# Will this change to a Trainium2 kernel pass its check?

The kernel runs 3 model parts in a row (ast, sdxl, stablelm) on the 8 cores of one Trainium2 chip. It is written with Tile and Bass and kept as a source tree under src/, which a build step joins into one file. The check builds it, runs it in the instruction-level simulator with the race detector on, and compares the outputs with a reference. The source before the change passes.

## The change

~~~diff
--- a/src/ast/attention.py
+++ b/src/ast/attention.py
@@ -2,11 +2,9 @@
 from src.common import norm, selfattention
 from src.common.env import BF16, F32, P, TOK
 from src.common.headsplit import HALF
-def run(env, i, x, stats, cols, late, rows, bias, loads, waiting):
+def run(env, i, x, stats, cols, late, rows, bias, waiting):
     mem, w = env.mem, {n: env.ins["ast_w_" + n][i] for n in ("q", "k", "v", "o", "up", "down")}
     own, weights = selfattention.load(env, SPLIT, KT, w["q"], w["k"], w["v"]), {}
-    if loads:
-        loads()
     hT = mem.tile("hT", [P, 2, KT, HALF], BF16)
     norm.to_features(env, x, D, stats, EPS, lambda: cols["g_a"], lambda: cols["b_a"], hT[:].rearrange("p a k t -> p k a t"), busy=9 if i else 4)
     bias.ready()
@@ -14,7 +12,7 @@
         weights["o"] = env.stream.load(w["o"], O_CUTS, run=1)
         weights["up"] = env.stream.load(w["up"], UP_CUTS[: EARLY[i]])
     x, stats = selfattention.run(
-        env, SPLIT, hT, x, KT, own, weights, mem.tile("x_mid", [TOK, D], F32), rows["o"], busy=(12, 10)[i], bias=bias, bias_v=lambda: late["b_v"], loads=(load,), waiting=waiting)
+        env, SPLIT, hT, x, KT, own, weights, mem.tile("x_mid", [TOK, D], F32), rows["o"], busy=(12, 20)[i], bias=bias, bias_v=lambda: late["b_v"], loads=(load,), waiting=waiting)
     weights["up"].pieces += env.stream.load(w["up"], UP_CUTS[EARLY[i] :]).pieces
     weights["down"] = env.stream.load(w["down"], DOWN_CUTS, run=1)
     return x, stats, weights
--- a/src/ast/layer.py
+++ b/src/ast/layer.py
@@ -40,9 +40,9 @@
         self.early, self.late = Layered(vectors.early, i), Layered(vectors.late, i)
         self.rows = {n[2:]: row[i] for n, row in vectors.rows.items()}
         self.bias = Biases(vectors, i)
-    def attention(self, x, stats, loads=None, waiting=None):
+    def attention(self, x, stats, waiting=None):
         self.env.mem.scope = self.scope
-        return attention.run(self.env, self.i, x, stats, self.early, self.late, self.rows, self.bias, loads, waiting)
+        return attention.run(self.env, self.i, x, stats, self.early, self.late, self.rows, self.bias, waiting)
     def ffn(self, x, stats, weights, out, again=None):
         self.env.mem.scope = self.scope
         return ffn.run(self.env, self.i, x, stats, weights, self.late, self.rows, out, again)
--- a/src/common/norm.py
+++ b/src/common/norm.py
@@ -20,19 +20,21 @@
         nc.scalar.activation(rstd[:], mv[:, 1:2], ACT.Ln, bias=env.epsilon(eps, self.t))
         nc.scalar.activation(rstd[:], rstd[:], ACT.Exp, scale=-0.5)
         return mv[:, 0:1], rstd[:]
-def turned(env, x, d, stats, eps, finish, busy=8):
+def turned(env, x, d, stats, eps, finish, busy=8, work=None):
     nc, mem = env.nc, env.mem
-    keep_warm(env, busy)
     mean, rstd = stats.finish(eps)
     kt, t = d // P, x.shape[0]
     z = mem.tile("z", [t, d], BF16)
     nc.vector.tensor_scalar(z[:], x[:, :d], mean, rstd, op0=ALU.subtract, op1=ALU.mult)
+    if work:
+        work()
+    keep_warm(env, busy)
     banks = [mem.bank([P, -(-kt // 2), t], BF16) for _ in range(2)]
     for k in range(kt):
         nc.tensor.transpose(banks[k % 2][:, k // 2, :], z[:, k::kt], env.ident[:t, :t])
     for k in range(kt):
         finish(k, banks[k % 2][:, k // 2, :])
-def to_features(env, x, d, stats, eps, gain, bias, out, busy=8):
+def to_features(env, x, d, stats, eps, gain, bias, out, busy=8, work=None):
     def finish(k, ps):
         g, b = gain()[:, k : k + 1], bias()[:, k : k + 1]
         if len(out.shape) == 4:
@@ -41,5 +43,5 @@
             env.nc.scalar.activation(out[:, k], ps, ACT.Identity, scale=g, bias=b)
         else:
             env.nc.vector.tensor_scalar(out[:, k], ps, g, b, op0=ALU.mult, op1=ALU.add)
-    turned(env, x, d, stats, eps, finish, busy)
+    turned(env, x, d, stats, eps, finish, busy, work)
 
--- a/src/schedule.py
+++ b/src/schedule.py
@@ -29,7 +29,7 @@
     x, stats, weights = asts[0].attention(x, stats, waiting=lambda: consts.build_late(env))
     mem.scope = "ast0"
     x, stats = asts[0].ffn(x, stats, weights, mem.tile("x_end", [TOK, AST_D], F32))
-    x, stats, weights = asts[1].attention(x, stats, loads=lambda: sdxl.scoped(sdxl.source.load), waiting=lambda: sdxl.scoped(sdxl.source.make))
+    x, stats, weights = asts[1].attention(x, stats)
     lm.scoped(lm.tables.prepare)
     mem.scope = "ast"
     y0 = mem.tile("y0", [TOK, SDXL_D], BF16)
--- a/src/sdxl/cross_attention.py
+++ b/src/sdxl/cross_attention.py
@@ -5,8 +5,9 @@
     mem = env.mem
     w_o = env.stream.load(env.ins["sdxl_w_co"], SQUARE_CUTS)
     hT = mem.tile("hT", [P, KT, TOK], BF16)
-    norm.to_features(env, x, D, stats, EPS, lambda: cols["g_c"], lambda: cols["b_c"], hT, busy=11)
+    norm.to_features(env, x, D, stats, EPS, lambda: cols["g_c"], lambda: cols["b_c"], hT, busy=0, work=source.make)
     qkv.queries(env, w_q, hT, KT, 0)
+    source.turn_keys()
     mix = mem.tile("mix", [TOK, D], BF16)
     crossattend.cross_attend(env, HEADS, source.key, source.value, mix, lambda: qkv.queries(env, w_q, hT, KT, 1))
     mixT = mem.tile("mixT", [P, KT, TOK], BF16)
--- a/src/sdxl/layer.py
+++ b/src/sdxl/layer.py
@@ -10,18 +10,11 @@
         self.env = env
         self.cols = Columns(env, small, pick("g_a", "b_a", "g_c", "b_c", "g_m", "b_m"), pick("b_gate", "b_up"))
         self.rows = {n: row[0] for n, row in rows(env, small, "rows", pick("b_o", "b_co", "b_down")).items()}
-    def scoped(self, work):
-        before, self.env.mem.scope = self.env.mem.scope, "sdxl"
-        work()
-        self.env.mem.scope = before
     def run(self, x, stats, out, at_queries, next_layer):
         env, cols, rows, self.env.mem.scope = self.env, self.cols, self.rows, "sdxl"
         env.nc.vector.tensor_copy(x[:, AST_D:], x[:, : D - AST_D])
         own = selfattention.load(env, SPLIT, KT, *(env.ins["sdxl_w_" + n] for n in "qkv"))
-        def waiting():
-            self.source.turn_keys()
-            at_queries()
-        x, stats, w_cq = self_attention.run(env, x, stats, own, cols, rows["b_o"], waiting)
+        x, stats, w_cq = self_attention.run(env, x, stats, own, self.source, cols, rows["b_o"], at_queries)
         x, stats = cross_attention.run(env, x, stats, w_cq, self.source, cols, rows["b_co"])
         return ffn.run(env, x, stats, cols, rows["b_down"], out, *next_layer)
 
--- a/src/sdxl/memory.py
+++ b/src/sdxl/memory.py
@@ -19,7 +19,7 @@
             ps = self.env.mem.bank([P, 8, P], BF16, ring="spare")
             for k in range(8):
                 self.env.nc.tensor.transpose(ps[:, k, :], self.src[:, k0 + k :: MEM_KT], self.env.ident[:])
-            self.env.copy(self.memT[:, k0 : k0 + 8, :], ps[:], "act" if k0 else "dve")
+            self.env.copy(self.memT[:, k0 : k0 + 8, :], ps[:], "act")
     def product(self, name, region):
         ps, own = self.env.mem.bank([P, MINE], F32, ring="spare"), self.env.mem.tile("own_c" + name, [P, MINE], BF16)
         for k in range(MEM_KT):
--- a/src/sdxl/plan.py
+++ b/src/sdxl/plan.py
@@ -5,8 +5,8 @@
     table = (
         ("cols", 4 * 70, 1, "setup", "sdxl.gate_up"), ("direct", 2 * 60, 1, "setup", "sdxl.norm"), ("packed", 2 * P, 1, "setup", "sdxl.norm"),
         ("rows", 2 * D, 1, "setup", "sdxl.down"),
-        ("mem_in", 2 * MEM_D, 1, "ast0.up", "ast1.norm"), ("memT", 2 * MEM_D, 1, "ast1.norm", "ast1.norm"),
-        ("own_ck", D // 4, 1, "ast1.norm", "ast1.attend"), ("own_cv", D // 4, 1, "ast1.norm", "ast1.attend"), ("mem_kT", 2 * D, 1, "sdxl.qkv", "sdxl.cross"),
+        ("mem_in", 2 * MEM_D, 1, "sdxl.attend", "sdxl.cq"), ("memT", 2 * MEM_D, 1, "sdxl.cq", "sdxl.cq"),
+        ("own_ck", D // 4, 1, "sdxl.cq", "sdxl.cross"), ("own_cv", D // 4, 1, "sdxl.cq", "sdxl.cross"), ("mem_kT", 2 * D, 1, "sdxl.cq", "sdxl.cross"),
         ("x_self", 4 * D, 1, "sdxl.out", "sdxl.co"), ("x_cross", 4 * D, 1, "sdxl.co", "sdxl.down"),
         ("z", 2 * D, 1, "sdxl.norm", "sdxl.gate_up"), ("hT", 2 * KT * TOK, 1, "sdxl.norm", "sdxl.gate_up"),
         ("flat", KT * CORES * TOK, 2, "sdxl.qkv", "sdxl.qkv"), ("kept", 2 * CORES * TOK, 1, "sdxl.qkv", "sdxl.qkv"),
--- a/src/sdxl/self_attention.py
+++ b/src/sdxl/self_attention.py
@@ -2,12 +2,13 @@
 from src.common.env import BF16, F32, P, TOK
 from src.common.headsplit import HALF
 from src.sdxl.config import D, EPS, KT, O_CUTS, SPLIT, SQUARE_CUTS
-def run(env, x, stats, own, cols, row, waiting):
+def run(env, x, stats, own, source, cols, row, waiting):
     mem, weights = env.mem, {}
     hT = mem.tile("hT", [P, 2, KT, HALF], BF16)
     norm.to_features(env, x, D, stats, EPS, lambda: cols["g_a"], lambda: cols["b_a"], hT[:].rearrange("p a k t -> p k a t"))
     def load():
         weights["o"] = env.stream.load(env.ins["sdxl_w_o"], O_CUTS, run=1)
+        source.load()
         weights["cq"] = env.stream.load(env.ins["sdxl_w_cq"], SQUARE_CUTS)
     x, stats = selfattention.run(
         env, SPLIT, hT, x, KT, own, weights, mem.tile("x_self", [TOK, D], F32), row, busy=24, loads=(load,), waiting=waiting)
~~~

## Review

The diff moves source.load into the o-projection load hook and source.make into the cross-attention norm, and re-dates mem_in, memT, own_ck, own_cv and mem_kT in src/sdxl/plan.py. What do load, make and turn_keys in src/sdxl/memory.py allocate, read, write and wait for, and which PSUM rings and queues do they name?

~~~text
$ cat -n src/sdxl/memory.py | sed -n '1,60p'
1	from src.common.env import BF16, CORES, F32, HEAD, P
2	from src.sdxl.config import D, MEM_D, MEM_KT
3	MINE = D // CORES
4	PAIRS = D // P
5	class Memory:
6	    def __init__(self, env):
7	        self.env = env
8	    def load(self):
9	        env = self.env
10	        self.w = {n: env.stream.load(env.ins["sdxl_w_c" + n], [(0, MEM_KT, 0, MINE)]) for n in "kv"}
11	        self.src = env.mem.tile("mem_in", [P, MEM_D], BF16)
12	        env.nc.sync.dma_start(out=self.src[:], in_=env.ins["sdxl_mem"][:, :])
13	    def make(self):
14	        self.turn()
15	        self.keys, self.values = (self.product(n, region) for n, region in (("k", "r3a"), ("v", "r3b")))
16	    def turn(self):
17	        self.memT = self.env.mem.tile("memT", [P, MEM_KT, P], BF16)
18	        for k0 in range(0, MEM_KT, 8):
19	            ps = self.env.mem.bank([P, 8, P], BF16, ring="spare")
20	            for k in range(8):
21	                self.env.nc.tensor.transpose(ps[:, k, :], self.src[:, k0 + k :: MEM_KT], self.env.ident[:])
22	            self.env.copy(self.memT[:, k0 : k0 + 8, :], ps[:], "act" if k0 else "dve")
23	    def product(self, name, region):
24	        ps, own = self.env.mem.bank([P, MINE], F32, ring="spare"), self.env.mem.tile("own_c" + name, [P, MINE], BF16)
25	        for k in range(MEM_KT):
26	            self.env.nc.tensor.matmul(ps[:], lhsT=self.memT[:, k, :], rhs=self.w[name].at(k, 0, MINE), start=k == 0, stop=k == MEM_KT - 1)
27	        self.env.nc.scalar.copy(own[:], ps[:])
28	        out = self.env.net.region(region, D)
29	        self.env.net.gather(out.rearrange("p (r f) -> p r f", r=CORES), own[:], "R p f -> S p R f")
30	        return out
31	    def turn_keys(self):
32	        self.kT = self.env.mem.tile("mem_kT", [P, PAIRS, P], BF16)
33	        for g, m0 in enumerate(range(0, PAIRS, PAIRS // 2)):
34	            ps = self.env.mem.bank([P, PAIRS // 2, P], BF16, ring="spare")
35	            for m in range(PAIRS // 2):
36	                self.env.nc.tensor.transpose(ps[:, m, :], self.keys[:, (m0 + m) * P : (m0 + m + 1) * P], self.env.ident[:])
37	            self.env.copy(self.kT[:, m0 : m0 + PAIRS // 2], ps[:], ("dve", "act")[g])
38	    def key(self, pair):
39	        return self.kT[:, pair, :]
40	    def value(self, h):
41	        return self.values[:, h * HEAD : (h + 1) * HEAD]
~~~

Memory.load streams two weights and puts mem_in by nc.sync; make takes spare banks, fills own_ck and own_cv and gathers into regions r3a and r3b; turn_keys reads the gathered keys. Hazards named: region overlap in r3a and r3b, gather semaphore counts, tile lifetimes, spare banks, stream ring order. Following net.region and net.gather from lines 28 and 29: where are they defined, and which code uses each region?

~~~text
$ grep -rnE 'region\(|"r[0-9][a-z]?"|def gather|\.gather\(|\.exchange\(|class (Net|Arena|Stream|Memory)|"spare"|def bank|\.make\b|turn_keys|keep_warm|def scoped' src
src/sdxl/config.py:23:DOWN_PLACES = ("r0a", "r0b", "r1a")
src/sdxl/layer.py:13:    def scoped(self, work):
src/sdxl/layer.py:22:            self.source.turn_keys()
src/sdxl/memory.py:5:class Memory:
src/sdxl/memory.py:15:        self.keys, self.values = (self.product(n, region) for n, region in (("k", "r3a"), ("v", "r3b")))
src/sdxl/memory.py:19:            ps = self.env.mem.bank([P, 8, P], BF16, ring="spare")
src/sdxl/memory.py:24:        ps, own = self.env.mem.bank([P, MINE], F32, ring="spare"), self.env.mem.tile("own_c" + name, [P, MINE], BF16)
src/sdxl/memory.py:28:        out = self.env.net.region(region, D)
src/sdxl/memory.py:29:        self.env.net.gather(out.rearrange("p (r f) -> p r f", r=CORES), own[:], "R p f -> S p R f")
src/sdxl/memory.py:31:    def turn_keys(self):
src/sdxl/memory.py:34:            ps = self.env.mem.bank([P, PAIRS // 2, P], BF16, ring="spare")
src/sdxl/ffn.py:4:from src.common.warm import keep_warm
src/sdxl/ffn.py:6:PLACES = ("r2a", "r2b")
src/sdxl/ffn.py:19:    keep_warm(env, ARRIVAL)
src/schedule.py:32:    x, stats, weights = asts[1].attention(x, stats, loads=lambda: sdxl.scoped(sdxl.source.load), waiting=lambda: sdxl.scoped(sdxl.source.make))
src/common/norm.py:2:from src.common.warm import keep_warm
src/common/norm.py:25:    keep_warm(env, busy)
src/common/warm.py:2:def keep_warm(env, n, ring="one"):
src/common/arena.py:7:    "spare": (0, 1, 2, 3),
src/common/arena.py:34:class Arena:
src/common/arena.py:51:    def bank_at(self, shape, dtype, place):
src/common/arena.py:53:    def bank(self, shape, dtype, ring="one"):
src/common/spreadffn.py:4:from src.common.warm import keep_warm
src/common/spreadffn.py:12:        half = env.net.region(places[a], CORES * kt * HALF).rearrange("p (r f) -> p r f", r=CORES)
src/common/spreadffn.py:13:        arrival = env.net.gather(half, hT[:, a].rearrange("p k t -> p (k t)"), "R p f -> S p R f", arrival)
src/common/spreadffn.py:60:        got[b] = env.net.region(places[b], CORES * (n1 - n0), rows=TOK).rearrange("p (r d) -> p r d", r=CORES)
src/common/spreadffn.py:65:            keep_warm(env, 4)
src/common/stream.py:23:class Stream:
src/common/selfattention.py:7:from src.common.warm import keep_warm
src/common/selfattention.py:23:    keep_warm(env, busy)
src/common/selfattention.py:33:    keep_warm(env, 6)
src/common/plan.py:13:REGIONS = {"r0a": 8192, "r0b": 8192, "r1a": 4096, "r2a": 7680, "r2b": 7680} | {"r1b": 4096, "r3a": 4096, "r3b": 2560, "r4": 1024}
src/common/headsplit.py:6:HALVES = ("r0a", "r0b")
src/common/headsplit.py:7:FULL, SHARED = "r1b", "r4"
src/common/headsplit.py:40:            "full": env.net.region(FULL, CORES * split.own, rows=TOK).rearrange("t (r d) -> t r d", r=CORES),
src/common/headsplit.py:41:            "shared": env.net.region(SHARED, CORES * HEAD, rows=HALF).rearrange("t (r d) -> t r d", r=CORES),
src/common/exchange.py:4:class Net:
src/common/exchange.py:12:    def region(self, name, n, at=0, rows=P):
src/common/exchange.py:22:    def gather(self, out, own, pattern, behind=None, **sizes):
src/common/exchange.py:30:            self.gather(every[:, part], y[:, part], "R p f -> S (R p) f", behind)
(56 lines in all)
~~~

The list, cut at 40 of 56 lines, showed Net in src/common/exchange.py and the region sizes in src/common/plan.py line 13: r3a 4096, r3b 2560, r1b 4096, r0a and r0b 8192. Following Net.region and Net.gather: how does a gather signal arrival, with which semaphores, and what guards a reused region?

~~~text
$ cat -n src/common/exchange.py | sed -n '1,60p'
1	from src.common.env import BF16, CORES, P
2	from src.common.order import after
3	GROUPS = [list(range(CORES))]
4	class Net:
5	    def __init__(self, env, stack, regions, results, exchanges):
6	        self.env = env
7	        self.tiles = {name: env.mem.tile(name, [P, size // 2], BF16) for name, size in regions.items()}
8	        self.results = {name: env.nc.dram_tensor(name, list(shape), BF16) for name, shape in results.items()}
9	        outs = [tile[:] for tile in self.tiles.values()] + [r[:, :] for r in self.results.values()]
10	        self.cc = stack.enter_context(env.tc.collective(replica_groups=GROUPS, shared_outs=outs, sems=exchanges))
11	        self.free = list(self.cc.sems)
12	    def region(self, name, n, at=0, rows=P):
13	        return self.tiles[name][:rows, at : at + n]
14	    def send(self, out, own, behind=None, **pattern):
15	        sem = self.free.pop(0)
16	        inc = self.cc.remote_dma_broadcast_einops(out, own, remote_sem=sem, **pattern)
17	        if behind is not None:
18	            after(self.env, self.cc.last_trigger, behind)
19	        return sem, inc, out
20	    def arrived(self, sem, inc, out):
21	        return self.cc.wait_inc(sem, inc, acquire=[out])
22	    def gather(self, out, own, pattern, behind=None, **sizes):
23	        return self.arrived(*self.send(out, own, behind, repeat=pattern, sizes=sizes or None))
24	    def scatter(self, out, own, pattern, behind=None, **sizes):
25	        return self.arrived(*self.send(out, own, behind, rearrange=pattern, sizes=sizes or None))
26	    def result(self, name, y, out, behind=None, parts=1):
27	        every, n = self.results[name], y.shape[1] // parts
28	        columns = [slice(i * n, (i + 1) * n) for i in range(parts)]
29	        for part in columns:
30	            self.gather(every[:, part], y[:, part], "R p f -> S (R p) f", behind)
31	        def store():
32	            for part in columns:
33	                self.env.nc.sync.dma_start(out=out[:, part], in_=every[:, part], max_dma_last_dim=4096)
34	        return store
~~~

Each exchange takes its own semaphore from Net.free (line 15) and hands it to cc.wait_inc with its region in acquire= (line 21), so no count in these lines is shared; what protects a remote region from early overwrite is not shown here. Following the self_attention hunk into selfattention.run: where do loads, waiting and keep_warm fall against exchanges and the spare banks?

~~~text
$ cat -n src/common/selfattention.py | sed -n '1,50p'
1	import concourse.bass as bass
2	from src.common import attend, residual, spreadffn
3	from src.common.env import BF16, F32, HEAD, P, TOK
4	from src.common.headsplit import HALVES, TILES, Back
5	from src.common.ownheads import Projections
6	from src.common.section import Section
7	from src.common.warm import keep_warm
8	def load(env, split, kt, q, k, v):
9	    columns = split.columns(env.pid)
10	    part = lambda w, i: w[:, bass.ds(*columns[i])]
11	    if split.full == 1:
12	        parts = {"k": [part(k, 0), part(k, 1)], "q": [part(q, 0), part(q, 1)]}
13	    else:
14	        parts = {"k": [part(k, 0)], "q": [part(q, 0)], "m": [part(k, 1), part(q, 1)]}
15	    return env.stream.load_own(kt, parts | {"v": [part(v, 0), part(v, 1)]})
16	def run(env, split, hT, x, kt, own, weights, out, row, busy, bias=None, bias_v=None, loads=(), waiting=None):
17	    halves, arrival = spreadffn.share(env, hT, kt, HALVES)
18	    env.stream.hold_for(arrival)
19	    for function in loads:
20	        function()
21	    if waiting:
22	        waiting()
23	    keep_warm(env, busy)
24	    heads = Projections(env, split, halves, [env.net.tiles[r] for r in HALVES], kt, own, bias)
25	    with Section(env, "project", ("pe", "act", "dve")) as s:
26	        heads.run(s)
27	    mixed = [env.mem.tile("full", [P, TILES, split.own], BF16), env.mem.tile("shared", [P, TILES // 2, HEAD], BF16)]
28	    attend.Units(env, split, heads.keys, heads.values, mixed).run()
29	    back = Back(env, split)
30	    for name, tile in zip(("full", "shared"), mixed):
31	        arrival = back.send(name, tile)
32	    env.stream.hold_for(arrival)
33	    keep_warm(env, 6)
34	    mixT, n = env.mem.tile("mixT", [P, kt, TOK], BF16), split.full_tiles
35	    bias_v = (bias_v()[:, :n], bias_v()[:, n:]) if bias_v else (None, None)
36	    attend.turn_full(env, back.landed["full"], mixT[:, :n], bias_v[0])
37	    turn_rest = lambda: attend.turn_shared(env, back.landed["shared"], mixT[:, n:], bias_v[1])
38	    return residual.add_product(env, x, row, weights["o"], mixT, kt, kt * P, out, steps=((0, n, None), (n, kt, turn_rest)))
~~~

Lines 19 to 24 and 28 answer: loads run, then waiting, then keep_warm, all before Projections is built and before attend. So mem_in is taken and written ahead of the projections although the plan starts it at sdxl.attend. Following mem.tile and mem.bank from the earlier list into src/common/arena.py: are stage spans used to share bytes, and how are overlaps between tiles ordered?

~~~text
$ cat -n src/common/arena.py | sed -n '1,80p'
1	ALIGN = 64
2	BANK = 2048
3	RINGS = {
4	    "one": (0, 1, 2, 3, 4, 5, 6, 7),
5	    "scores": (0, 2), "turned": (4, 5), "mixed": (6, 7),
6	    "second": (4, 5),
7	    "spare": (0, 1, 2, 3),
8	    "cross": (0, 1, 2), "cross_turned": (4, 5), "cross_mixed": (6, 7),
9	    "lm_product": (0, 1, 2, 3, 4, 5), "lm_turn": (6, 7),
10	    "lm_scores": (0, 1), "lm_turned": (2, 3), "lm_mixed": (4, 5), "lm_out": (6, 7),
11	}
12	def place(buffers, stages, late):
13	    at = {name: i for i, name in enumerate(stages)}
14	    placed, offsets, ends = [], {}, []
15	    is_late = lambda key: at[buffers[key][2]] >= at[late]
16	    for key in sorted(buffers, key=lambda key: (is_late(key), -buffers[key][0])):
17	        if is_late(key) and not ends:
18	            ends.append(max(o + n for o, n, _, _ in placed))
19	        size, copies, first, last = buffers[key]
20	        size = -(-size // ALIGN) * ALIGN
21	        born, dies = at[first], at[last]
22	        assert born <= dies, key
23	        offsets[key] = []
24	        for _ in range(copies):
25	            taken = sorted((o, o + n) for o, n, b, d in placed if b <= dies and born <= d)
26	            spot = 0
27	            for lo, hi in taken:
28	                if spot + size <= lo:
29	                    break
30	                spot = max(spot, hi)
31	            placed.append((spot, size, born, dies))
32	            offsets[key].append(spot)
33	    return offsets, ends[0], max(o + n for o, n, _, _ in placed)
34	class Arena:
35	    def __init__(self, stack, tc, buffers, stages, late):
36	        self.offsets, self.early_end, self.late_end = place(buffers, stages, late)
37	        self.limits = {key: entry[0] for key, entry in buffers.items()}
38	        self.turn, self.ring_turn = dict.fromkeys(self.offsets, 0), dict.fromkeys(RINGS, 0)
39	        self.scope = ""
40	        self.pool = stack.enter_context(tc.sbuf_pool(name="arena", bufs=1))
41	        self.psum = stack.enter_context(tc.psum_pool(name="banks", bufs=1))
42	    def tile(self, name, shape, dtype):
43	        key = (self.scope, name) if (self.scope, name) in self.offsets else ("", name)
44	        size = 4 if "32" in str(dtype) else 2
45	        for n in shape[1:]:
46	            size *= n
47	        assert size <= self.limits[key], (key, size, self.limits[key])
48	        spots = self.offsets[key]
49	        self.turn[key] += 1
50	        return self.pool.tile(shape, dtype, name=name, offset=spots[(self.turn[key] - 1) % len(spots)])
51	    def bank_at(self, shape, dtype, place):
52	        return self.psum.tile(shape, dtype, name="bank%d" % place, offset=BANK * place)
53	    def bank(self, shape, dtype, ring="one"):
54	        places = RINGS[ring]
55	        self.ring_turn[ring] += 1
56	        return self.psum.tile(shape, dtype, name=ring, offset=BANK * places[(self.ring_turn[ring] - 1) % len(places)])
~~~

Arena.place (lines 12 to 33) can give the same bytes to tiles with disjoint stage spans, larger ones first among the early and then among the late, and Arena.tile takes an offset from that plan. So mem_in, planned from sdxl.attend but taken before Projections, may lie on a tile of sdxl.qkv such as flat or kept, named in the diff. Following the plan hunk: which entries of src/sdxl/plan.py span sdxl.qkv, sdxl.attend and sdxl.cq?

~~~text
$ cat -n src/sdxl/plan.py | sed -n '1,50p'
1	from src.common.env import CORES, P, TOK
2	from src.sdxl.config import D, KT, MEM_D, MINE, SPLIT
3	STAGES = ["sdxl." + s for s in ("norm", "qkv", "attend", "out", "cq", "cross", "co", "gate_up", "down")]
4	def buffers():
5	    table = (
6	        ("cols", 4 * 70, 1, "setup", "sdxl.gate_up"), ("direct", 2 * 60, 1, "setup", "sdxl.norm"), ("packed", 2 * P, 1, "setup", "sdxl.norm"),
7	        ("rows", 2 * D, 1, "setup", "sdxl.down"),
8	        ("mem_in", 2 * MEM_D, 1, "ast0.up", "ast1.norm"), ("memT", 2 * MEM_D, 1, "ast1.norm", "ast1.norm"),
9	        ("own_ck", D // 4, 1, "ast1.norm", "ast1.attend"), ("own_cv", D // 4, 1, "ast1.norm", "ast1.attend"), ("mem_kT", 2 * D, 1, "sdxl.qkv", "sdxl.cross"),
10	        ("x_self", 4 * D, 1, "sdxl.out", "sdxl.co"), ("x_cross", 4 * D, 1, "sdxl.co", "sdxl.down"),
11	        ("z", 2 * D, 1, "sdxl.norm", "sdxl.gate_up"), ("hT", 2 * KT * TOK, 1, "sdxl.norm", "sdxl.gate_up"),
12	        ("flat", KT * CORES * TOK, 2, "sdxl.qkv", "sdxl.qkv"), ("kept", 2 * CORES * TOK, 1, "sdxl.qkv", "sdxl.qkv"),
13	        ("kT", 2 * CORES * TOK, 2, "sdxl.qkv", "sdxl.attend"), ("values", 12 * SPLIT.width, 1, "sdxl.qkv", "sdxl.attend"), ("p", 2 * CORES * TOK, 4, "sdxl.attend", "sdxl.attend"),
14	        ("full", 12 * SPLIT.own, 1, "sdxl.attend", "sdxl.out"), ("shared", 6 * 64, 1, "sdxl.attend", "sdxl.out"),
15	        ("p4", 2 * 4 * P, 3, "sdxl.cross", "sdxl.cross"), ("pT4", 2 * 4 * TOK, 3, "sdxl.cross", "sdxl.cross"),
16	        ("mix", 2 * D, 1, "sdxl.attend", "sdxl.co"), ("mixT", 2 * KT * TOK, 1, "sdxl.attend", "sdxl.co"),
17	        ("hid", 2 * MINE // P * CORES * TOK, 1, "sdxl.gate_up", "sdxl.down"),
18	        ("gelu", 4 * 4 * TOK, 3, "sdxl.gate_up", "sdxl.gate_up"),
19	        ("part", 2 * 6 * 512, 2, "sdxl.down", "sdxl.down"), 
20	    )
21	    return {("sdxl", name): rest for name, *rest in table}
~~~

In sdxl, flat (two copies) and kept live in sdxl.qkv alone, so mem_in from sdxl.attend on may lie on them: a possible cycle, since Projections would have to wait for make in cross_attention. Whether it does depends on placement. Following REGIONS at src/common/plan.py line 13: what else enters the placement, in which stage order and sizes?

~~~text
$ cat -n src/common/plan.py | sed -n '1,60p'
1	from src.ast import plan as ast_plan
2	from src.common.env import P
3	from src.sdxl import plan as sdxl_plan
4	from src.stablelm import plan as stablelm_plan
5	SHARED = {
6	    "ident": (2 * P, 1), "eps": (64, 2), "ones": (2 * 3 * 96, 1), "one": (2, 1), "fuel": (2 * 512, 1), "stats": (6 * 4 * 5, 2), "mv": (8, 4), "rstd": (4, 4),
7	    "top": (32, 6), "sums": (32, 4), "inv": (32, 4),
8	}
9	UNTIL = {
10	    "queries": (2 * 10 * 2 * 96, 1, "sdxl.cross"), "pT": (2 * 6 * P, 3, "sdxl.attend"),
11	    "both": (12, 1, "sdxl.attend"), "mine": (8, 1, "sdxl.attend"), "units": (2 * 15 * P, 1, "sdxl.attend"),
12	}
13	REGIONS = {"r0a": 8192, "r0b": 8192, "r1a": 4096, "r2a": 7680, "r2b": 7680} | {"r1b": 4096, "r3a": 4096, "r3b": 2560, "r4": 1024}
14	LATE = "sdxl.gate_up"
15	RESULTS = {"y0": (768, 768), "y1": (768, 1280)}
16	EXCHANGES = 36
17	def stages():
18	    return ["setup", *ast_plan.STAGES, *sdxl_plan.STAGES, *stablelm_plan.STAGES]
19	def buffers():
20	    order = stages()
21	    out = {("", name): (size, copies, order[0], order[-1]) for name, (size, copies) in SHARED.items()}
22	    out |= {("", name): (size, copies, order[0], last) for name, (size, copies, last) in UNTIL.items()}
23	    out |= {("", name): (size, 1, order[0], order[-1]) for name, size in REGIONS.items()}
24	    return out | ast_plan.buffers() | sdxl_plan.buffers() | stablelm_plan.buffers()
~~~

Regions hold their own bytes from first to last stage. Largest first, r0a, r0b, r2a, r2b, each flat copy, x_self and r1a precede mem_in if SDXL sizes are as they look, so the gap likely left to mem_in covers flat. Following Projections, imported from src/common/ownheads.py: when are flat and kept taken and written relative to the mem_in load?

~~~text
$ cat -n src/common/ownheads.py | sed -n '1,50p'
1	from src.common.env import ACT, ALU, BF16, CORES, F32, HEAD, P
2	from src.common.headsplit import THIRDS, TILES
3	BANKS = ((0, 1, 2), (6, 7, 3))
4	VALUES = (4, 5)
5	class Projections:
6	    def __init__(self, env, split, halves, tiles, kt, w, bias=None):
7	        mem, self.env, self.split, self.halves, self.tiles, self.kt, self.w, self.bias = env.mem, env, split, halves, tiles, kt, w, bias
8	        self.wide = split.full == 2
9	        keys = lambda: mem.tile("kT", [P, TILES, CORES * 16], BF16)
10	        self.keys = [keys(), keys()] if self.wide else [keys()]
11	        self.values = mem.tile("values", [P, TILES, split.width], BF16)
12	        self.flat = [mem.tile("flat", [P, kt, THIRDS, P], BF16) for _ in range(2)]
13	        self.kept = mem.tile("kept", [P, THIRDS, P], F32)
14	        bank = lambda n: mem.bank_at([P, 512], F32, n)
15	        self.banks = [(bank(k), bank(q), bank(m) if self.wide else None) for k, q, m in BANKS]
16	        both, self.emptied = [bank(n) for n in VALUES], {}
17	        self.of_values = [both, both] if self.wide else [both[:1], both[1:]]
18	    def columns(self, a, name, bank):
19	        for k in range(self.kt):
20	            last = self.env.nc.tensor.matmul(bank[:, : THIRDS * P].rearrange("p (i t) -> p i t", i=THIRDS), lhsT=self.w.at(name, k), rhs=self.halves[a][:, k], start=k == 0, stop=k == self.kt - 1)
21	        self.s.pe.did(last)
22	        self.s.pe.touch(bank, self.tiles[a], self.w.slot)
23	        return bank[:, : THIRDS * P].rearrange("p (i t) -> p i t", i=THIRDS)
24	    def out(self, engine, function, bank, *tiles):
25	        steps, of = (self.s.act, self.env.nc.scalar) if engine == "act" else (self.s.dve, self.env.nc.vector)
26	        self.s.pe.wait(of, self.s.pe.count)
27	        steps.did(function(of))
28	        steps.touch(bank, *tiles)
29	    def scaled(self, out, in_, engine, bias):
30	        if engine == "act":
31	            return lambda e: e.activation(out, in_, ACT.Identity, scale=0.125, bias=bias) if bias is not None else e.mul(out, in_, 0.125)
32	        if bias is None:
33	            return lambda e: e.tensor_scalar(out, in_, 0.125, None, op0=ALU.mult)
34	        return lambda e: e.tensor_scalar(out, in_, 0.125, bias, op0=ALU.mult, op1=ALU.add)
35	    def pick(self, a, bank, ps, rows, out):
36	        env, mine = self.env, self.env.mine[rows, a : a + 1]
37	        bias = self.bias["q"][rows] if self.bias else None
38	        extra = [self.bias.tile] if self.bias else []
39	        if a == 0:
40	            self.out("act", lambda e: e.activation(self.kept[rows], ps[rows], ACT.Identity, scale=mine, **({"bias": bias} if bias is not None else {})), bank, self.kept, env.mine, *extra)
41	            self.kept_at = self.s.act.count
42	        else:
43	            self.s.act.wait(env.nc.vector, self.kept_at)
44	            self.out("dve", lambda e: e.scalar_tensor_tensor(out, ps[rows], mine, self.kept[rows], op0=ALU.mult, op1=ALU.add), bank, self.kept, env.mine, env.units)
45	    def copy_flat(self, a):
46	        src = self.halves[a].rearrange("p k i r t -> p (k i) r t")
47	        self.s.dve.did(self.env.nc.vector.tensor_copy(self.flat[a][:].rearrange("p k i (r t) -> p (k i) r t", r=CORES), src))
48	        self.s.dve.touch(self.flat[a], self.tiles[a])
49	        return self.s.dve.count
50	    def half(self, a):
~~~

Projections.__init__ takes both flat copies (line 12) and kept (line 13), and copy_flat writes flat on nc.vector (line 47), all after the loads hook. Whether mem_in covers flat still hangs on sizes and on entries from ast and stablelm, whose plans src/common/plan.py imports. What are D, KT, MEM_D and TOK, and which other entries reach from setup or ast stages towards sdxl?

~~~text
$ grep -rnE '^(D|KT|MEM_D|MEM_KT|TOK|STAGES|CORES|P|SPLIT|MINE)\b.*=|^ +\("[a-zA-Z_0-9]+", .*"(setup|ast[01]?\.[a-z_]+|sdxl\.(norm|qkv|attend|out|cq|cross|co))"\)?,|\("[a-zA-Z_0-9]+", [^"]*(first|s\(|at\(|i\b|%)' src
src/sdxl/config.py:2:D = 1280
src/sdxl/config.py:3:KT = D // 128
src/sdxl/config.py:6:MINE = HIDDEN // 8
src/sdxl/config.py:7:MEM_D = 2048
src/sdxl/config.py:8:MEM_KT = MEM_D // 128
src/sdxl/config.py:11:SPLIT = Split(2)
src/sdxl/plan.py:3:STAGES = ["sdxl." + s for s in ("norm", "qkv", "attend", "out", "cq", "cross", "co", "gate_up", "down")]
src/sdxl/plan.py:6:        ("cols", 4 * 70, 1, "setup", "sdxl.gate_up"), ("direct", 2 * 60, 1, "setup", "sdxl.norm"), ("packed", 2 * P, 1, "setup", "sdxl.norm"),
src/sdxl/plan.py:7:        ("rows", 2 * D, 1, "setup", "sdxl.down"),
src/sdxl/plan.py:8:        ("mem_in", 2 * MEM_D, 1, "ast0.up", "ast1.norm"), ("memT", 2 * MEM_D, 1, "ast1.norm", "ast1.norm"),
src/sdxl/plan.py:9:        ("own_ck", D // 4, 1, "ast1.norm", "ast1.attend"), ("own_cv", D // 4, 1, "ast1.norm", "ast1.attend"), ("mem_kT", 2 * D, 1, "sdxl.qkv", "sdxl.cross"),
src/sdxl/plan.py:10:        ("x_self", 4 * D, 1, "sdxl.out", "sdxl.co"), ("x_cross", 4 * D, 1, "sdxl.co", "sdxl.down"),
src/sdxl/plan.py:11:        ("z", 2 * D, 1, "sdxl.norm", "sdxl.gate_up"), ("hT", 2 * KT * TOK, 1, "sdxl.norm", "sdxl.gate_up"),
src/sdxl/plan.py:12:        ("flat", KT * CORES * TOK, 2, "sdxl.qkv", "sdxl.qkv"), ("kept", 2 * CORES * TOK, 1, "sdxl.qkv", "sdxl.qkv"),
src/sdxl/plan.py:13:        ("kT", 2 * CORES * TOK, 2, "sdxl.qkv", "sdxl.attend"), ("values", 12 * SPLIT.width, 1, "sdxl.qkv", "sdxl.attend"), ("p", 2 * CORES * TOK, 4, "sdxl.attend", "sdxl.attend"),
src/sdxl/plan.py:14:        ("full", 12 * SPLIT.own, 1, "sdxl.attend", "sdxl.out"), ("shared", 6 * 64, 1, "sdxl.attend", "sdxl.out"),
src/sdxl/plan.py:15:        ("p4", 2 * 4 * P, 3, "sdxl.cross", "sdxl.cross"), ("pT4", 2 * 4 * TOK, 3, "sdxl.cross", "sdxl.cross"),
src/sdxl/plan.py:16:        ("mix", 2 * D, 1, "sdxl.attend", "sdxl.co"), ("mixT", 2 * KT * TOK, 1, "sdxl.attend", "sdxl.co"),
src/sdxl/memory.py:3:MINE = D // CORES
src/common/env.py:7:CORES = 8
src/common/env.py:8:P = 128
src/common/env.py:9:TOK = 96
src/common/attend.py:37:        self.did("topped", u, nc.vector.tensor_reduce(out=self.tops[u % 4][:], in_=self.scores[u % 2][:, :, :KEYS], axis=AXIS.XY, op=ALU.max, negate=True), self.s.dve)
src/common/attend.py:59:            self.did("emptied", u, self.env.copy(self.env.wide[u % 3][:], self.turned(u), "act" if act else "dve"), steps)
src/common/attend.py:81:        self.did("left", g, nc.vector.tensor_tensor(out, self.accs[g % 2][:, : n * HEAD].rearrange("q (h e) -> q h e", e=HEAD), inv[:, :n].unsqueeze(2).to_broadcast([P, n, HEAD]), op=ALU.mult), self.s.dve)
src/ast/config.py:3:D = 768
src/ast/config.py:4:KT = D // 128
src/ast/config.py:8:SPLIT = Split(1)
src/ast/plan.py:3:STAGES = ["ast%d.%s" % (i, s) for i in range(LAYERS) for s in ("norm", "qkv", "attend", "out", "up", "down")]
src/ast/plan.py:6:        ("ast", "x_in"): (2 * D, 1, "setup", "ast0.out"), ("ast", "y0"): (2 * 1280, 1, "ast1.down", "sdxl.gate_up"),
src/ast/plan.py:7:        ("ast0", "x_end"): (4 * D, 1, "ast0.down", "ast1.out"),
src/ast/plan.py:8:        ("ast", "direct"): (2 * 24, 1, "setup", "ast0.norm"), ("ast", "cols"): (4 * 24, 1, "setup", "ast1.qkv"),
src/ast/plan.py:9:        ("ast", "own_b"): (8, 1, "setup", "ast0.qkv"), ("ast", "own_cols"): (16, 1, "setup", "ast1.qkv"),
src/ast/plan.py:10:        ("ast_late", "direct"): (2 * 24, 1, "setup", "ast0.out"), ("ast_late", "packed"): (2 * 128, 1, "setup", "ast0.out"), ("ast_late", "cols"): (4 * 84, 1, "setup", "ast1.down"),
src/ast/plan.py:11:        ("ast_late", "out_rows"): (4 * D, 1, "setup", "ast1.down"),
src/stablelm/config.py:1:D = 2048
src/stablelm/config.py:3:KT = SRC // 128
src/stablelm/config.py:11:MINE = HEADS * 64
src/stablelm/plan.py:3:STAGES = ["lm." + s for s in ("norm", "qkv", "attend")]
src/stablelm/plan.py:7:        ("cols", 4 * 6, 1, "setup", "lm.qkv"), ("packed", 2 * P, 1, "setup", "lm.qkv"), ("bias", 4 * 6, 1, "sdxl.gate_up", "lm.qkv"),
(50 lines in all)
~~~

D is 1280, KT 10, MEM_D 2048, TOK 96, CORES 8: each flat copy is 10*8*96 = 7680 bytes, mem_in 2*2048 = 4096, x_self 4*1280 = 5120. Ten of 50 lines were cut, all of them after line 7 of src/stablelm/plan.py, the last line printed. Which remaining entries there are at least 4096 bytes, or live through sdxl.attend to sdxl.cq?

~~~text
$ grep -rnE '"lm\.(norm|qkv|attend)"|ast%d|"ast(_late)?", "|[0-9a-zA-Z)], [1-9], (s|f|at|stage|first|"(norm|qkv|attend|out|up|down)")|\): \(.*, [1-9], |\(.*\+ "\.|% \(?i|, [1-9], "%' src
src/common/stream.py:26:        self.sems = [env.tc.alloc_semaphore("stream%d" % i) for i in range(in_flight)]
src/common/plan.py:23:    out |= {("", name): (size, 1, order[0], order[-1]) for name, size in REGIONS.items()}
src/ast/layer.py:39:        self.env, self.i, self.scope = env, i, "ast%d" % i
src/ast/plan.py:3:STAGES = ["ast%d.%s" % (i, s) for i in range(LAYERS) for s in ("norm", "qkv", "attend", "out", "up", "down")]
src/ast/plan.py:6:        ("ast", "x_in"): (2 * D, 1, "setup", "ast0.out"), ("ast", "y0"): (2 * 1280, 1, "ast1.down", "sdxl.gate_up"),
src/ast/plan.py:7:        ("ast0", "x_end"): (4 * D, 1, "ast0.down", "ast1.out"),
src/ast/plan.py:8:        ("ast", "direct"): (2 * 24, 1, "setup", "ast0.norm"), ("ast", "cols"): (4 * 24, 1, "setup", "ast1.qkv"),
src/ast/plan.py:9:        ("ast", "own_b"): (8, 1, "setup", "ast0.qkv"), ("ast", "own_cols"): (16, 1, "setup", "ast1.qkv"),
src/ast/plan.py:10:        ("ast_late", "direct"): (2 * 24, 1, "setup", "ast0.out"), ("ast_late", "packed"): (2 * 128, 1, "setup", "ast0.out"), ("ast_late", "cols"): (4 * 84, 1, "setup", "ast1.down"),
src/ast/plan.py:11:        ("ast_late", "out_rows"): (4 * D, 1, "setup", "ast1.down"),
src/ast/plan.py:14:        s = "ast%d." % i
src/ast/plan.py:16:            ("z", 2 * D, 1, s + "norm", s + "up"), ("hT", 2 * KT * TOK, 1, s + "norm", s + "up"),
src/ast/plan.py:17:            ("flat", KT * CORES * TOK, 2, s + "qkv", s + "qkv"), ("kept", 2 * CORES * TOK, 1, s + "qkv", s + "qkv"),
src/ast/plan.py:18:            ("kT", 2 * CORES * TOK, 1, s + "qkv", s + "attend"), ("values", 12 * SPLIT.width, 1, s + "qkv", s + "attend"), ("p", 2 * CORES * TOK, 4, s + "attend", s + "attend"),
src/ast/plan.py:19:            ("full", 12 * SPLIT.own, 1, s + "attend", s + "out"), ("shared", 6 * 64, 1, s + "attend", s + "out"),
src/ast/plan.py:20:            ("mixT", 2 * KT * TOK, 1, s + "attend", s + "out"),
src/ast/plan.py:21:            ("x_mid", 4 * D, 1, s + "out", s + "down"),
src/ast/plan.py:22:            ("hid", 2 * HIDDEN // 128 * TOK, 1, s + "up", s + "down"),
src/ast/plan.py:24:            out["ast%d" % i, name] = (size, copies, first, last)
src/build.py:20:    return SRC.parent / (module.replace(".", "/") + ".py")
src/build.py:195:        where.append((len(out), name.replace(".", "/") + ".py"))
src/build.py:201:    Path("lines_" + target.name + ".json").write_text(json.dumps(where))
src/stablelm/tables.py:36:                nc.gpsimd.tensor_copy(self.wide[:n, tiles, 1, at : at + TURN], sin)
src/stablelm/tables.py:37:                nc.gpsimd.tensor_scalar(self.wide[:n, tiles, 1, at + TURN : at + 2 * TURN], sin, -1.0, None, op0=ALU.mult)
src/stablelm/plan.py:7:        ("cols", 4 * 6, 1, "setup", "lm.qkv"), ("packed", 2 * P, 1, "setup", "lm.qkv"), ("bias", 4 * 6, 1, "sdxl.gate_up", "lm.qkv"),
src/stablelm/plan.py:8:        ("g_b", 2 * 4 * KT, 1, "setup", "lm.qkv"), ("gains", 4 * 2 * KT, 1, "sdxl.gate_up", "lm.qkv"),
src/stablelm/plan.py:9:        ("folded", 2 * 3 * KT * MINE, 1, "sdxl.gate_up", "lm.qkv"), ("scaled", 4 * MINE, 3, "sdxl.gate_up", "lm.qkv"),
src/stablelm/plan.py:10:        ("pick", 2 * (2 * P + OWN), 1, setup, "lm.attend"), ("swap", 2 * P, 1, setup, "lm.qkv"), ("mask32", 4 * P, 1, setup, "sdxl.norm"), ("mask", 2 * P, 1, setup, "lm.attend"),
src/stablelm/plan.py:11:        ("cosT", 2 * WIDE, 1, setup, "lm.qkv"), ("sinT", 2 * WIDE, 1, setup, "lm.qkv"), ("angles", 128, 1, "setup", "sdxl.norm"), ("wide", 16 * P, 1, setup, "sdxl.cq"),
src/stablelm/plan.py:12:        ("x2", 2 * D, 1, "sdxl.down", "lm.attend"), ("z", 2 * SRC, 1, "lm.norm", "lm.norm"), ("zT", 2 * KT * OWN, 1, "lm.norm", "lm.qkv"),
src/stablelm/plan.py:13:        ("plain", 2 * WIDE, 3, "lm.qkv", "lm.qkv"), ("by_cos", 2 * WIDE, 3, "lm.qkv", "lm.qkv"), ("by_sin", 2 * WIDE, 3, "lm.qkv", "lm.qkv"),
src/stablelm/plan.py:14:        ("qT_rot", 2 * PAIRS * WIDE, 1, "lm.qkv", "lm.attend"), ("kT_rot", 2 * PAIRS * WIDE, 1, "lm.qkv", "lm.attend"),
src/stablelm/plan.py:15:        ("values", 2 * len(TILES) * MINE, 1, "lm.qkv", "lm.attend"),
src/stablelm/plan.py:16:        ("p1", 4 * 320, 3, "lm.attend", "lm.attend"), ("pT1", 4 * len(TILES) * P, 2, "lm.attend", "lm.attend"), ("mix4", 2 * MINE, 2, "lm.attend", "lm.attend"),
src/stablelm/plan.py:17:        ("mixT_own", 2 * PAIRS * P, 3, "lm.attend", "lm.attend"), ("y2_own", 2 * MINE, 3, "lm.attend", "lm.attend"),
~~~

No ast entry exceeds 10*8*96 = 7680 bytes in the printed terms (ast flat 6*8*96 = 4608). Placement: r0a 0, r0b 8192, r2a 16384, r2b 24064, flat 31744 and 39424, x_self 31744 to 36864, r1a 47104; mem_in goes to 36864 to 40960, on both flat copies. Following pool.tile with offset from arena.py line 50: how does Tile treat an overlapping tile that is read later?

~~~text
$ grep -rnE '[Oo]verlap.*(tile|slot|release|live)|release.*(overlap|slot|last|wait)|[Dd]eadlock|after (it was |being )?released|def (tile|release)\(|stale' docs
(library or docs, not printed)
~~~

The search pointed to docs/trainium-docs/programming-models/02-tile.md: line 48 says hand-placed tiles may overlap and a first write waits on earlier written tiles; lines 62 and 206 name compile stops by deadlock. Following those lines: for mem_in, whose transposes come after the flat copies, does Tile put the flat writes behind those transposes (deadlock), or does a later read of the overwritten mem_in fall under another rule?

~~~text
$ cat -n docs/trainium-docs/programming-models/02-tile.md | sed -n '44,66p'
(library or docs, not printed)
~~~

The page answers: in 02-tile.md, line 48 lets tiles placed with offset= overlap and holds the first write of such a tile for the last use of those previously written there, and line 62 reports a compile stop where one instruction writes a tile over the bytes of a tile it reads. With mem_in at 36864 to 40960 on flat, the wait of line 48 closes a cycle. Remaining open: readers of r3a and r3b, stream slots, spare banks and the placement of own_ck and memT.

## Verdict

1. The change moves source.load into the loads hook of SDXL self-attention (selfattention.py lines 19-20), source.make into the cross-attention norm, and plans mem_in for sdxl.attend to sdxl.cq.
2. Before, mem_in was planned for ast0.up to ast1.norm, and loaded and read in ast1 attention, ahead of the SDXL projections.
3. Now the DMA into mem_in (memory.py line 12) precedes Projections, which takes both flat copies (ownheads.py line 12) and writes them in copy_flat (line 47). flat is planned for sdxl.qkv alone, so arena.py line 25 lets both share bytes.
4. Placement, largest first: r0a 0, r0b 8192, r2a 16384, r2b 24064, flat 31744 and 39424 (7680 each, to 47104), x_self 31744 to 36864, r1a, r1b and r3a from 47104. The first gap for mem_in (4096) is 36864 to 40960, on both flat copies. Any larger always-live stablelm table would likely shift these alike.
5. Tile makes the flat write wait for the last use of mem_in: the transposes of memory.py line 21, now in cross-attention. Those follow the attention that needs flat. This cycle weighs most and fires: deadlock, likely refused at build.
6. Semaphores: each exchange pops its own (exchange.py line 15), so these lines show no shared count. Open, weighed lighter: reuse of r3a and r3b, stream slots, spare banks, own_ck and memT bytes.

Forecast: deadlock.

## The check

~~~text
tile_stack_ast_sdxl_stablelm.py: 45 modules, 1727 lines
E   concourse.bass_interp.DeadlockException: Deadlock detected!
E   Tile flat_2068 (needed by I-5021, InstRemoteWaitInc from src/common/section.py:28) is waiting for a slot of tag 'offset=31744 bytes=7680 bufs=1 align_bytes=32' of pool 'arena' (bufs=1); live tiles on the bytes of that tag's free slots: mem_in_2012.
E   If tiles on the same bytes must be live at the same time, give one of them other bytes, for example with offset= or a larger ring window.
Core 0 deadlocked waiting for tile slot flat_2068 (space=SB, bytes=983040, tag=Some("offset=31744 bytes=7680 bufs=1 align_bytes=32_arena_95")) in I-5021
(cores stuck: [0]; every core's waits and its program are in check.log)
1 failed
~~~

## Finding the cause

The output confirms the cycle: flat_2068 waits for the slot at offset 31744 while mem_in_2012 is live. Giving mem_in an earlier first stage would separate them, but raises the arena peak and may meet tiles that die in sdxl.norm, such as mask32 and angles. Where is the arena's end used, and what does at_queries run after the loads hook?

~~~text
$ grep -rnE 'early_end|late_end|at_queries|usable|SBUF|assert |mask32|"angles"|tables\.|scoped\(|hold_for|keep_until|Stream\(' src
src/sdxl/layer.py:13:    def run(self, x, stats, out, at_queries, next_layer):
src/sdxl/layer.py:17:        x, stats, w_cq = self_attention.run(env, x, stats, own, self.source, cols, rows["b_o"], at_queries)
src/sdxl/ffn.py:8:    env.stream.narrow(env.mem.late_end)
src/sdxl/ffn.py:14:    acttables.use(env, acttables.GELU)
src/sdxl/ffn.py:16:    env.stream.hold_for(arrival)
src/sdxl/ffn.py:21:    acttables.use(env, acttables.EXP)
src/schedule.py:5:from src.common.env import BF16, F32, SBUF_BYTES, TOK, Env
src/schedule.py:16:    env.stream = Stream(env, mem.early_end, SBUF_BYTES)
src/schedule.py:20:    acttables.use(env, acttables.EXP)
src/schedule.py:33:    lm.scoped(lm.tables.prepare)
src/schedule.py:42:        lm.scoped(lm.load_rest)
src/schedule.py:45:        y0, stats, y1, at_queries=lambda: lm.scoped(lm.tables.build),
src/schedule.py:46:        next_layer=(lambda: lm.scoped(lm.load_first), at_gates, lambda: lm.scoped(lm.fold_first), lm.aside))
src/common/arena.py:22:        assert born <= dies, key
src/common/arena.py:36:        self.offsets, self.early_end, self.late_end = place(buffers, stages, late)
src/common/arena.py:47:        assert size <= self.limits[key], (key, size, self.limits[key])
src/common/stream.py:83:    def hold_for(self, marker):
src/common/project.py:5:    assert d == 1280
src/common/selfattention.py:18:    env.stream.hold_for(arrival)
src/common/selfattention.py:32:    env.stream.hold_for(arrival)
src/common/env.py:11:SBUF_BYTES = 212736
src/common/headsplit.py:29:        assert self.full == 1
src/ast/ffn.py:13:    acttables.use(env, acttables.GELU)
src/ast/ffn.py:49:    acttables.use(env, acttables.EXP)
src/build.py:87:            assert isinstance(n.ctx, ast.Load) and n.lineno == n.end_lineno, f"{at}: not supported"
src/stablelm/layer.py:13:    def scoped(self, work):
src/stablelm/tables.py:5:        self.env, self.angles = env, env.mem.tile("angles", [TOK, 4, 2, TURN], BF16)
src/stablelm/tables.py:22:        mask = mem.tile("mask32", [P, P], F32)
src/stablelm/plan.py:10:        ("pick", 2 * (2 * P + OWN), 1, setup, "lm.attend"), ("swap", 2 * P, 1, setup, "lm.qkv"), ("mask32", 4 * P, 1, setup, "sdxl.norm"), ("mask", 2 * P, 1, setup, "lm.attend"),
src/stablelm/plan.py:11:        ("cosT", 2 * WIDE, 1, setup, "lm.qkv"), ("sinT", 2 * WIDE, 1, setup, "lm.qkv"), ("angles", 128, 1, "setup", "sdxl.norm"), ("wide", 16 * P, 1, setup, "sdxl.cq"),
src/stablelm/attention.py:37:            last = nc.tensor.matmul(s[out, bank, n0:n1], lhsT=self.env.ident[:, :n], rhs=self.tables.mask[:, :n], start=False, stop=True)
src/stablelm/attention.py:38:        self.did("scored", u, last, self.s.pe, self.qT, self.kT, self.env.ident, self.tables.mask)
src/stablelm/qkv.py:40:        nc.vector.tensor_tensor(cos[:], plain[:], self.tables.cos[:], op=ALU.mult)
src/stablelm/qkv.py:41:        self.did("multiplied", u, nc.vector.tensor_tensor(sin[:], plain[:], self.tables.sin[:], op=ALU.mult), self.s.dve, plain, cos, sin, self.tables.cos, self.tables.sin)
src/stablelm/qkv.py:49:            last = nc.tensor.matmul(bank[:, :WIDE], lhsT=self.tables.swap[:], rhs=sin[:], start=False, stop=True)
src/stablelm/qkv.py:50:            self.did("rotated", u, last, self.s.pe, bank, cos, sin, self.env.ident, self.tables.swap)
src/stablelm/out.py:13:            nc.tensor.matmul(ps[:n], lhsT=self.tables.pick[:, at : at + n], rhs=self.slices[:, r, :], start=r == cores[0], stop=False)
~~~

schedule.py line 16 starts the stream window at mem.early_end and ends it at SBUF_BYTES (env.py line 11, 212736), while line 45 runs lm.tables.build as at_queries, after the loads hook. A longer mem_in therefore narrows the stream. How does src/common/stream.py place pieces and recycle bytes in a narrower window?

~~~text
$ cat -n src/common/stream.py | sed -n '1,80p'
1	from src.common.env import BF16, P
2	from src.common.order import after
3	ALIGN = 64
4	class Weight:
5	    def __init__(self, pieces):
6	        self.pieces, self.given = pieces, []
7	    def at(self, k, c0, c1, step=1):
8	        for (k0, k1, n0, n1), view, _ in self.pieces:
9	            if k0 <= k < k1 and n0 <= c0 and c1 <= n1:
10	                return view[:, k - k0, c0 - n0 : c1 - n0 : step]
11	        raise KeyError((k, c0, c1))
12	    def slots(self, c0, c1):
13	        return [slot for (_, _, n0, n1), _, slot in self.pieces if n0 < c1 and c0 < n1]
14	    def finished(self, column):
15	        ready = [slot for (_, _, _, n1), _, slot in self.pieces if n1 <= column and slot not in self.given]
16	        self.given += ready
17	        return ready
18	class Own:
19	    def __init__(self, slot, views):
20	        self.slot, self.views = slot, views
21	    def at(self, name, k):
22	        return self.views[name][:, k, :]
23	class Stream:
24	    def __init__(self, env, base, end, in_flight=4):
25	        self.env, self.base, self.end, self.head = env, base, end, base
26	        self.sems = [env.tc.alloc_semaphore("stream%d" % i) for i in range(in_flight)]
27	        self.count, self.gates, self.between = 0, [], {}
28	    def place(self, size):
29	        size = -(-size // ALIGN) * ALIGN
30	        if self.head + size > self.end:
31	            self.head = self.base
32	        at, self.head = self.head, self.head + size
33	        return at
34	    def narrow(self, base):
35	        self.base, self.head = base, max(self.head, base)
36	    def issue(self, slot, copies):
37	        env, sem = self.env, self.sems[self.count % len(self.sems)]
38	        self.count += 1
39	        with env.tc.tile_critical(name="stream", done={(sem, 16 * len(copies)): [slot[:]]}):
40	            for marker in self.gates:
41	                after(env, env.tc.active_crit_inst, marker)
42	            for out, src in copies:
43	                env.nc.sync.dma_start(out=out, in_=src).then_inc(sem, 16)
44	        self.gates = []
45	        if self.count in self.between:
46	            self.between.pop(self.count).issue(env.nc.sync)
47	    def slot(self, *shape):
48	        n = 2
49	        for size in shape:
50	            n *= size
51	        return self.env.mem.pool.tile([P, *shape], BF16, name="w", offset=self.place(n))
52	    def load(self, dram, cuts, run=None):
53	        kt = dram.shape[0] // P
54	        run = run or kt
55	        tiled = dram.rearrange("(r p i) n -> p r i n", p=P, i=run)
56	        pieces = []
57	        for k0, k1, n0, n1 in cuts:
58	            slot = self.slot((k1 - k0) * (n1 - n0))
59	            if run == kt:
60	                view, src = slot[:].rearrange("p (k n) -> p k n", k=k1 - k0), tiled[:, 0, k0:k1, n0:n1]
61	            else:
62	                view, src = slot[:].rearrange("p (r i n) -> p r i n", i=run, n=n1 - n0), tiled[:, k0 // run : k1 // run, :, n0:n1]
63	            self.issue(slot, [(view, src)])
64	            pieces.append(((k0, k1, n0, n1), slot[:].rearrange("p (k n) -> p k n", k=k1 - k0), slot))
65	        return Weight(pieces)
66	    def load_own(self, kt, parts):
67	        widths = {name: sum(src.shape[1] for src in sources) for name, sources in parts.items()}
68	        slot, views, copies, at = self.slot(kt * sum(widths.values())), {}, [], 0
69	        for name, sources in parts.items():
70	            views[name], c = slot[:, at : at + kt * widths[name]].rearrange("p (k n) -> p k n", k=kt), 0
71	            at += kt * widths[name]
72	            for src in sources:
73	                copies.append((views[name][:, :, c : c + src.shape[1]], src.rearrange("(p k) n -> p k n", k=kt)))
74	                c += src.shape[1]
75	        self.issue(slot, copies)
76	        return Own(slot, views)
77	    def load_again(self, dram, full, kt, n):
78	        slot, rest = self.slot(kt, n), dram.shape[0] - full * kt
79	        self.env.nc.gpsimd.memset(slot[64:], 0.0)
80	        self.issue(slot, [
~~~

schedule.py line 45 names lm.tables.build, and src/stablelm/plan.py ends mask32 and angles at sdxl.norm. Which step is in prepare and which in build: are mask32, angles and wide written or read by build, after mem_in has been loaded?

~~~text
$ cat -n src/stablelm/tables.py | sed -n '1,60p'
1	from src.common.env import ALU, BF16, F32, P, TOK
2	from src.stablelm.config import NEVER, OWN, TOKENS, TURN, WIDE
3	class Tables:
4	    def __init__(self, env, small):
5	        self.env, self.angles = env, env.mem.tile("angles", [TOK, 4, 2, TURN], BF16)
6	        whole = TOKENS // TOK
7	        for j, name in enumerate(("stablelm_cos", "stablelm_sin")):
8	            src = env.ins[name]
9	            small.add(self.angles, self.angles[:, :whole, j, :], src[: TOK * whole, :].rearrange("(i t) c -> t i c", t=TOK))
10	            small.add(self.angles, self.angles[: TOKENS - TOK * whole, whole, j, :], src[TOK * whole :, :])
11	    def prepare(self):
12	        env, nc, mem = self.env, self.env.nc, self.env.mem
13	        self.pick = mem.tile("pick", [TOK, P + OWN + P], BF16)
14	        nc.gpsimd.memset(self.pick[:], 0.0)
15	        nc.gpsimd.affine_select(
16	            out=self.pick[:], in_=self.pick[:], compare_op=ALU.not_equal, fill=1.0, base=2 * P - 1, pattern=[[-2, P + OWN + P]], channel_multiplier=1)
17	        self.swap = mem.tile("swap", [P, P], BF16)
18	        nc.gpsimd.memset(self.swap[:], 0.0)
19	        for at in (0, 64):
20	            nc.gpsimd.tensor_copy(self.swap[:, at : at + TURN], env.ident[:, at + TURN : at + 2 * TURN])
21	            nc.gpsimd.tensor_copy(self.swap[:, at + TURN : at + 2 * TURN], env.ident[:, at : at + TURN])
22	        mask = mem.tile("mask32", [P, P], F32)
23	        nc.gpsimd.memset(mask[:], 0.0)
24	        nc.gpsimd.affine_select(out=mask[:], in_=mask[:], compare_op=ALU.is_ge, fill=NEVER, base=0, pattern=[[-1, P]], channel_multiplier=1)
25	        self.mask = mem.tile("mask", [P, P], BF16)
26	        nc.gpsimd.tensor_copy(self.mask[:], mask[:])
27	        self.wide = mem.tile("wide", [TOK, 4, 2, P], BF16)
28	        nc.gpsimd.memset(self.wide[:, :, 0, :], 1.0)
29	        nc.gpsimd.memset(self.wide[:, :, 1, :], 0.0)
30	        last = TOKENS % TOK
31	        for tiles, n in ((slice(0, 3), TOK), (slice(3, 4), last)):
32	            for at in (0, 64):
33	                cos, sin = self.angles[:n, tiles, 0, :], self.angles[:n, tiles, 1, :]
34	                for half in (0, TURN):
35	                    nc.gpsimd.tensor_copy(self.wide[:n, tiles, 0, at + half : at + half + TURN], cos)
36	                nc.gpsimd.tensor_copy(self.wide[:n, tiles, 1, at : at + TURN], sin)
37	                nc.gpsimd.tensor_scalar(self.wide[:n, tiles, 1, at + TURN : at + 2 * TURN], sin, -1.0, None, op0=ALU.mult)
38	    def build(self):
39	        env, nc, mem = self.env, self.env.nc, self.env.mem
40	        self.cos, self.sin = mem.tile("cosT", [P, WIDE], BF16), mem.tile("sinT", [P, WIDE], BF16)
41	        nc.vector.memset(self.cos[:, TOKENS:], 0.0)
42	        nc.vector.memset(self.sin[:, TOKENS:], 0.0)
43	        for j, out in enumerate((self.cos, self.sin)):
44	            ps = mem.bank([P, 4, TOK], BF16)
45	            for i in range(4):
46	                n = min(TOKENS - TOK * i, TOK)
47	                nc.tensor.transpose(ps[:, i, :n], self.wide[:n, i, j, :], env.ident[:n, :n])
48	            nc.vector.tensor_copy(out[:, :TOKENS], ps[:].rearrange("p i t -> p (i t)")[:, :TOKENS])
~~~

The stream reuses bytes in ring order on nc.sync (lines 28 to 33 and 43), and a higher base shifts the first offset (line 25) and the offset to which the ring wraps (line 31); Tables.build touches wide but neither mask32 nor angles, which prepare uses. Still open are the regions: which lines name r1a, r1b, r2a, r2b, r3a, r3b or r4, or hold a region in a constant?

~~~text
$ grep -rnE '"r[0-9][ab]?"|net\.tiles|PLACES|FULL|SHARED\b|HALVES|region\(' src
src/sdxl/config.py:23:DOWN_PLACES = ("r0a", "r0b", "r1a")
src/sdxl/memory.py:15:        self.keys, self.values = (self.product(n, region) for n, region in (("k", "r3a"), ("v", "r3b")))
src/sdxl/memory.py:28:        out = self.env.net.region(region, D)
src/sdxl/ffn.py:5:from src.sdxl.config import ARRIVAL, D, DOWN_BLOCKS, DOWN_CUTS, DOWN_PLACES, EPS, KT, MINE, UP_CUTS
src/sdxl/ffn.py:6:PLACES = ("r2a", "r2b")
src/sdxl/ffn.py:15:    halves, arrival = spreadffn.share(env, hT, KT, PLACES)
src/sdxl/ffn.py:20:    hid = spreadffn.hidden(env, halves, PLACES, KT, MINE // P, weights, cols, ("b_gate", "b_up"), aside)
src/sdxl/ffn.py:24:    spreadffn.down(env, x, row, hid, w_down, DOWN_BLOCKS, DOWN_PLACES, out, stats, lambda b: b in again and stats.add(again[b]))
src/common/spreadffn.py:12:        half = env.net.region(places[a], CORES * kt * HALF).rearrange("p (r f) -> p r f", r=CORES)
src/common/spreadffn.py:40:        s.pe.release(*(env.net.tiles[place] for place in places), *(slot for w in weights for _, _, slot in w.pieces))
src/common/spreadffn.py:60:        got[b] = env.net.region(places[b], CORES * (n1 - n0), rows=TOK).rearrange("p (r d) -> p r d", r=CORES)
src/common/selfattention.py:4:from src.common.headsplit import HALVES, TILES, Back
src/common/selfattention.py:17:    halves, arrival = spreadffn.share(env, hT, kt, HALVES)
src/common/selfattention.py:24:    heads = Projections(env, split, halves, [env.net.tiles[r] for r in HALVES], kt, own, bias)
src/common/plan.py:5:SHARED = {
src/common/plan.py:13:REGIONS = {"r0a": 8192, "r0b": 8192, "r1a": 4096, "r2a": 7680, "r2b": 7680} | {"r1b": 4096, "r3a": 4096, "r3b": 2560, "r4": 1024}
src/common/plan.py:21:    out = {("", name): (size, copies, order[0], order[-1]) for name, (size, copies) in SHARED.items()}
src/common/headsplit.py:6:HALVES = ("r0a", "r0b")
src/common/headsplit.py:7:FULL, SHARED = "r1b", "r4"
src/common/headsplit.py:40:            "full": env.net.region(FULL, CORES * split.own, rows=TOK).rearrange("t (r d) -> t r d", r=CORES),
src/common/headsplit.py:41:            "shared": env.net.region(SHARED, CORES * HEAD, rows=HALF).rearrange("t (r d) -> t r d", r=CORES),
src/common/exchange.py:12:    def region(self, name, n, at=0, rows=P):
src/stablelm/config.py:5:FULL = AGAIN // KT
src/stablelm/fold.py:2:from src.stablelm.config import AGAIN, FULL, KT, MINE, PAIRS, SRC
src/stablelm/fold.py:3:REST = AGAIN - FULL * KT
src/stablelm/fold.py:11:            small.add(self.vectors, self.vectors[:FULL, j, 1, :], v[SRC : SRC + FULL * KT].rearrange("(p k) -> p k", k=KT))
src/stablelm/fold.py:12:            small.add(self.vectors, self.vectors[FULL : FULL + 1, j, 1, :REST], v[SRC + FULL * KT :].unsqueeze(0))
src/stablelm/fold.py:20:            again = env.stream.load_again(w[SRC:, :], FULL, KT, MINE)
src/stablelm/enter.py:13:            half = env.net.region(("r2a", "r2b")[g], CORES * HALF * OWN).rearrange("p (r f) -> p r f", r=CORES)
src/stablelm/enter.py:18:    slices = env.net.region("r1b", D, rows=TOK).rearrange("p (r c) -> p r c", r=CORES)
src/stablelm/attention.py:128:        part = env.net.region(("r0a", "r0b", "r1a")[i], CORES * PAIRS * (n1 - n0)).rearrange("p (r f) -> p r f", r=CORES)
src/stablelm/qkv.py:28:            self.did("product", u, last, self.s.pe, self.acc[u], self.w, *(self.env.net.tiles[r] for r in ("r2a", "r2b")))
src/stablelm/out.py:18:        every = env.net.region(("r2a", "r2b", "r3a")[i], D, rows=n).rearrange("p (r c) -> p r c", r=CORES)
~~~

Also open is whether the cross-attention code keeps PSUM banks or tiles across source.make and source.turn_keys. Following qkv.queries and crossattend from the cross_attention hunk: in which lines are banks taken, queries defined, and key and value called?

~~~text
$ grep -rnE 'def queries|def cross_attend|bank\(|bank_at\(|"queries"|mem_kT|\bkey\(|\bvalue\(' src
src/sdxl/plan.py:9:        ("own_ck", D // 4, 1, "sdxl.cq", "sdxl.cross"), ("own_cv", D // 4, 1, "sdxl.cq", "sdxl.cross"), ("mem_kT", 2 * D, 1, "sdxl.cq", "sdxl.cross"),
src/sdxl/memory.py:19:            ps = self.env.mem.bank([P, 8, P], BF16, ring="spare")
src/sdxl/memory.py:24:        ps, own = self.env.mem.bank([P, MINE], F32, ring="spare"), self.env.mem.tile("own_c" + name, [P, MINE], BF16)
src/sdxl/memory.py:32:        self.kT = self.env.mem.tile("mem_kT", [P, PAIRS, P], BF16)
src/sdxl/memory.py:34:            ps = self.env.mem.bank([P, PAIRS // 2, P], BF16, ring="spare")
src/sdxl/memory.py:38:    def key(self, pair):
src/sdxl/memory.py:40:    def value(self, h):
src/common/norm.py:32:    banks = [mem.bank([P, -(-kt // 2), t], BF16) for _ in range(2)]
src/common/warm.py:3:    ps = env.mem.bank([P, 512], F32, ring=ring)
src/common/arena.py:51:    def bank_at(self, shape, dtype, place):
src/common/arena.py:53:    def bank(self, shape, dtype, ring="one"):
src/common/spreadffn.py:19:    banks = [[mem.bank([P, THIRDS, CORES * 16], F32) for _ in weights] for _ in range(DEPTH)]
src/common/spreadffn.py:47:        part, banks = mem.tile("part", [P, TILES, n1 - n0], BF16), [mem.bank([P, n1 - n0], F32) for _ in range(TILES)]
src/common/spreadffn.py:66:        ps = mem.bank([TOK, n1 - n0], F32)
src/common/project.py:9:    bank = bank or env.mem.bank([P, 512], F32, ring=ring)
src/common/project.py:16:    banks = [env.mem.bank([TOK, n1 - n0], F32) for n0, n1 in columns]
src/common/consts.py:19:    env.queries = env.mem.tile("queries", [P, 10, 2, TOK], BF16)
src/common/plan.py:10:    "queries": (2 * 10 * 2 * 96, 1, "sdxl.cross"), "pT": (2 * 6 * P, 3, "sdxl.attend"),
src/common/vectors.py:30:            turned = self.env.mem.bank([P, m], BF16)
src/common/ownheads.py:14:        bank = lambda n: mem.bank_at([P, 512], F32, n)
src/common/ownheads.py:15:        self.banks = [(bank(k), bank(q), bank(m) if self.wide else None) for k, q, m in BANKS]
src/common/ownheads.py:16:        both, self.emptied = [bank(n) for n in VALUES], {}
src/common/crossattend.py:4:def cross_attend(env, heads, keys_of, value_of, mix, second_half):
src/common/crossattend.py:9:        s[g] = mem.bank([TOK, GROUP, P], F32, ring="cross")
src/common/crossattend.py:20:        turned, pT[g] = mem.bank([P, GROUP, TOK], BF16, ring="cross_turned"), mem.tile("pT4", [P, GROUP, TOK], BF16)
src/common/crossattend.py:25:        n, h0, acc = size(g), GROUP * g, mem.bank([TOK, GROUP * (HEAD + 1)], F32, ring="cross_mixed")
src/common/attend.py:12:        self.scores = [mem.bank([P, 2, 512], F32, ring="scores") for _ in range(2)]
src/common/attend.py:13:        self.flips = [mem.bank([P, 512], F32, ring="turned") for _ in range(2)]
src/common/attend.py:14:        self.accs = [mem.bank([P, 512], F32, ring="mixed") for _ in range(2)]
src/common/attend.py:96:        ps = env.mem.bank([P, 4, TOK], BF16)
src/common/attend.py:101:    ps = env.mem.bank([P, 2, TOK], BF16)
src/common/attend.py:111:    banks = [mem.bank([P, half, t], BF16) for _ in range(2)]
src/common/qkv.py:3:def queries(env, w, hT, kt, g):
src/ast/ffn.py:15:    ups = [mem.bank([P, GROUP, TOK], F32) for _ in range(TILES // GROUP)]
src/ast/ffn.py:16:    downs = [mem.bank([TOK, n1 - n0], F32) for n0, n1 in blocks]
src/stablelm/tables.py:44:            ps = mem.bank([P, 4, TOK], BF16)
src/stablelm/fold.py:43:        bank = self.env.mem.bank([P, PAIRS], F32)
src/stablelm/attention.py:14:        self.scores = [mem.bank_at([P, 2, 512], F32, n) for n in (0, 2)]
src/stablelm/attention.py:15:        self.flips = [mem.bank_at([P, 512], F32, n) for n in (4, 5)]
src/stablelm/attention.py:16:        self.acc, self.back = mem.bank_at([P, HEADS, HEAD], F32, 6), mem.bank_at([P, 512], F32, 7)
(43 lines in all)
~~~

Apart from their sizes in src/common/plan.py line 13, regions r3a and r3b are named only in src/sdxl/memory.py line 15 before src/stablelm/out.py line 18 takes r3a later, so no self-attention exchange names them. Still open: the cross_attention hunk passes busy=0 to keep_warm. Does src/common/warm.py stand a count of zero, given that line 3 takes a PSUM bank?

~~~text
$ cat -n src/common/warm.py | sed -n '1,12p'
1	from src.common.env import F32, P
2	def keep_warm(env, n, ring="one"):
3	    ps = env.mem.bank([P, 512], F32, ring=ring)
4	    for _ in range(n):
5	        env.nc.tensor.matmul(ps[:], lhsT=env.ident[:], rhs=env.fuel[:], start=True, stop=True)
~~~

The bank list shows queries kept in one tile and crossattend on its own rings. The build message names flat_2068 as waiting and mem_in_2012 as live on its bytes; check.log may list further waits. Which lines of check.log name mem_in_2012, flat_2068 or other tiles that wait on each other?

~~~text
$ grep -rnE 'mem_in_|flat_2068|memT_|own_c[kv]_|mem_kT_' check.log
10041:Core 0 deadlocked waiting for tile slot flat_2068 (space=SB, bytes=983040, tag=Some("offset=31744 bytes=7680 bufs=1 align_bytes=32_arena_95")) in instruction I-5021
11281:I-2081: DVE TensorCopy out=[sym_ap(flat_2068)] in=[sym_ap(r0a_100)]  update:S[steps_dve]++1 layer=timed_kernel
11323:I-2123:  PE Matmult no_sync_deps=[I-2122] out=[sym_ap(bank4_2077)] in=[sym_ap(w_1933), sym_ap(flat_2068)] start_tensor_calc=True stop_tensor_calc=False tile_size=(128, 128) tile_position=(0, 0)  layer=timed_kernel
11324:I-2124:  PE Matmult no_sync_deps=[I-2123] out=[sym_ap(bank4_2077)] in=[sym_ap(w_1933), sym_ap(flat_2068)] start_tensor_calc=False stop_tensor_calc=False tile_size=(128, 128) tile_position=(0, 0)  layer=timed_kernel
11325:I-2125:  PE Matmult no_sync_deps=[I-2124] out=[sym_ap(bank4_2077)] in=[sym_ap(w_1933), sym_ap(flat_2068)] start_tensor_calc=False stop_tensor_calc=False tile_size=(128, 128) tile_position=(0, 0)  layer=timed_kernel
11326:I-2126:  PE Matmult no_sync_deps=[I-2125] out=[sym_ap(bank4_2077)] in=[sym_ap(w_1933), sym_ap(flat_2068)] start_tensor_calc=False stop_tensor_calc=False tile_size=(128, 128) tile_position=(0, 0)  layer=timed_kernel
11327:I-2127:  PE Matmult no_sync_deps=[I-2126] out=[sym_ap(bank4_2077)] in=[sym_ap(w_1933), sym_ap(flat_2068)] start_tensor_calc=False stop_tensor_calc=False tile_size=(128, 128) tile_position=(0, 0)  layer=timed_kernel
11328:I-2128:  PE Matmult no_sync_deps=[I-2127] out=[sym_ap(bank4_2077)] in=[sym_ap(w_1933), sym_ap(flat_2068)] start_tensor_calc=False stop_tensor_calc=False tile_size=(128, 128) tile_position=(0, 0)  layer=timed_kernel
11329:I-2129:  PE Matmult no_sync_deps=[I-2128] out=[sym_ap(bank4_2077)] in=[sym_ap(w_1933), sym_ap(flat_2068)] start_tensor_calc=False stop_tensor_calc=False tile_size=(128, 128) tile_position=(0, 0)  layer=timed_kernel
11330:I-2130:  PE Matmult no_sync_deps=[I-2129] out=[sym_ap(bank4_2077)] in=[sym_ap(w_1933), sym_ap(flat_2068)] start_tensor_calc=False stop_tensor_calc=False tile_size=(128, 128) tile_position=(0, 0)  layer=timed_kernel
11331:I-2131:  PE Matmult no_sync_deps=[I-2130] out=[sym_ap(bank4_2077)] in=[sym_ap(w_1933), sym_ap(flat_2068)] start_tensor_calc=False stop_tensor_calc=False tile_size=(128, 128) tile_position=(0, 0)  layer=timed_kernel
11332:I-2132:  PE Matmult no_sync_deps=[I-2131] out=[sym_ap(bank4_2077)] in=[sym_ap(w_1933), sym_ap(flat_2068)] start_tensor_calc=False stop_tensor_calc=True tile_size=(128, 128) tile_position=(0, 0)  layer=timed_kernel
11333:I-2133:  PE Matmult no_sync_deps=[I-2132] out=[sym_ap(bank4_2077)] in=[sym_ap(w_1933), sym_ap(flat_2068)] start_tensor_calc=True stop_tensor_calc=False tile_size=(128, 128) tile_position=(0, 0)  layer=timed_kernel
11334:I-2134:  PE Matmult no_sync_deps=[I-2133] out=[sym_ap(bank4_2077)] in=[sym_ap(w_1933), sym_ap(flat_2068)] start_tensor_calc=False stop_tensor_calc=False tile_size=(128, 128) tile_position=(0, 0)  layer=timed_kernel
[cut]
~~~

The log answers in part: line 10041 names flat_2068 as the tile waiting for its slot, and line 11281 has the nc.vector copy into flat_2068. keep_warm with zero passes takes a bank and issues no matmul. Does a first stage of sdxl.qkv for mem_in give it bytes apart from both flat copies and let the kernel build and pass?

The message says that flat_2068, at offset 31744 with 7680 bytes, waits for a slot while mem_in_2012 is live on its bytes. The plan hunk starts mem_in at sdxl.attend, so Arena.place (arena.py line 25) counts it as disjoint from flat, planned for sdxl.qkv alone, and puts mem_in at 36864. But the self_attention hunk calls source.load in the loads hook (selfattention.py line 20), before Projections takes flat (ownheads.py line 12). Tile holds the first write of flat until the last use of mem_in, the transposes of memory.py line 21. The change moved those into cross-attention, behind the attention that needs flat. The first stage of mem_in in the plan hunk is what sets it off.

~~~diff
--- a/src/sdxl/plan.py
+++ b/src/sdxl/plan.py
@@ -5,7 +5,7 @@
     table = (
         ("cols", 4 * 70, 1, "setup", "sdxl.gate_up"), ("direct", 2 * 60, 1, "setup", "sdxl.norm"), ("packed", 2 * P, 1, "setup", "sdxl.norm"),
         ("rows", 2 * D, 1, "setup", "sdxl.down"),
-        ("mem_in", 2 * MEM_D, 1, "sdxl.attend", "sdxl.cq"), ("memT", 2 * MEM_D, 1, "sdxl.cq", "sdxl.cq"),
+        ("mem_in", 2 * MEM_D, 1, "sdxl.qkv", "sdxl.cq"), ("memT", 2 * MEM_D, 1, "sdxl.cq", "sdxl.cq"),
         ("own_ck", D // 4, 1, "sdxl.cq", "sdxl.cross"), ("own_cv", D // 4, 1, "sdxl.cq", "sdxl.cross"), ("mem_kT", 2 * D, 1, "sdxl.cq", "sdxl.cross"),
         ("x_self", 4 * D, 1, "sdxl.out", "sdxl.co"), ("x_cross", 4 * D, 1, "sdxl.co", "sdxl.down"),
         ("z", 2 * D, 1, "sdxl.norm", "sdxl.gate_up"), ("hT", 2 * KT * TOK, 1, "sdxl.norm", "sdxl.gate_up"),
~~~

The build should pass the flat_2068 wait, since mem_in is then placed apart from flat, kept, kT and values. The stream window likely shrinks somewhat and wraps elsewhere; the whole check likely passes, with a stall in the stream ring as the main remaining risk.

~~~text
tile_stack_ast_sdxl_stablelm.py: 45 modules, 1727 lines
Relative error of output 0 in the simulator: 3.851e-03
Relative error of output 1 in the simulator: 4.680e-03
Relative error of output 2 in the simulator: 4.831e-03
1 passed
~~~

## Why

The changed kernel stops at the build in a deadlock over tile slots: flat_2068 waits while mem_in_2012 is live on its bytes. src/sdxl/plan.py started mem_in at sdxl.attend and planned flat for sdxl.qkv alone, so Arena.place could overlap them. Yet source.load fills mem_in before Projections takes flat, and the transposes that read mem_in now come in cross-attention. By 02-tile.md, where SBUF or PSUM tiles placed with offset= (and without auto_bufs) share bytes, a tile's first write is held for the last use of those written there before. Starting mem_in at sdxl.qkv, the one line altered, made the check pass.

Here the build failed with mem_in loaded before SDXL's flat, read after it and placed on its bytes; the check passed where mem_in's span included flat's stage and, in the source before, where its last read came ahead of that flat.

Read before the verdict: src/sdxl/memory.py:1-60, src/common/exchange.py:1-60, src/common/selfattention.py:1-50, src/common/arena.py:1-80, src/sdxl/plan.py:1-50, src/common/plan.py:1-60, src/common/ownheads.py:1-50, docs/trainium-docs/programming-models/02-tile.md:44-66.
